# Will this change to a Trainium2 kernel pass its check?

The kernel runs 3 model parts in a row (electra, cnx2, lstm) on the 8 cores of one Trainium2 chip. It is written with Tile and Bass and kept as a source tree under src/, which a build step joins into one file. The check builds it, runs it in the instruction-level simulator with the race detector on, and compares the outputs with a reference. The source before the change passes.

## The change

~~~diff
--- a/src/common/stream.py
+++ b/src/common/stream.py
@@ -7,7 +7,7 @@
     return n
 class Stream:
     def __init__(self, env):
-        self.env, self.groups = env, {}
+        self.env, self.groups, self.vectors_later = env, {}, {}
         self.rings = [[env.tc.alloc_semaphore(f"stream_{k}_{n}") for n in range(RING)] for k in range(2)]
         self.turn = 0
     def load(self, loads, after=None, limit=LIMIT):
@@ -35,6 +35,7 @@
                 at += 1
             self.groups[key] = (loads[first:at], limit)
     def advance(self, key):
+        self.vectors(self.vectors_later.pop(key, ()))
         loads, limit = self.groups.pop(key, ((), 0))
         if loads:
             self.load(loads, self.env.tile(key)[:], limit)
--- a/src/schedule.py
+++ b/src/schedule.py
@@ -29,7 +29,8 @@
 def plan_loads(env):
     ll = l_load.loads(env)
     small, now = e_load.loads(env)
-    env.stream.vectors(small + c_load.vector_loads(env) + ll["small"])
+    env.stream.vectors(small)
+    env.stream.vectors_later = {"e_got_a": c_load.vector_loads(env), "c_edges": ll["small"][:5], "c_hall_0": ll["small"][5:]}
     env.stream.load(now)
     rest = c_load.loads(env, 0) + c_load.loads(env, 1) + ll["in"] + ll["back"] + ll["out"] + ll["up"] + ll["down"]
     sizes = {"e_got_a": 3.6, "c_edges": 1.2, "c_hall_0": 0.6, "c_sizes_0": 0.5, "c_got_0": 1.3, "c_hall_1": 0.6, "c_sizes_1": 0.5, "c_got_1": 0.7}
@@ -61,8 +62,8 @@
         c_load.edges(env)
         c_mlp.clear_edges(env)
         l_load.clear_pads(env)
+        open_first_round(env)
         plan_loads(env)
-        open_first_round(env)
         e_chain.run(env)
         c_chain.run(env)
         env.side.add("lstm prepare", l_load.prepare(env))
~~~

## Review

The change defers small vector loads to later keys and opens the first round before the loads are planned. How does src/common/stream.py issue its vector loads, and which semaphores and queues does it use?

~~~text
$ cat -n src/common/stream.py | sed -n '1,70p'
1	RING = 12
2	LIMIT = 4_000_000
3	def size(ap):
4	    n = 2
5	    for d in ap.shape:
6	        n *= d
7	    return n
8	class Stream:
9	    def __init__(self, env):
10	        self.env, self.groups = env, {}
11	        self.rings = [[env.tc.alloc_semaphore(f"stream_{k}_{n}") for n in range(RING)] for k in range(2)]
12	        self.turn = 0
13	    def load(self, loads, after=None, limit=LIMIT):
14	        nc, ring = self.env.nc, self.rings[self.turn % 2]
15	        self.turn += 1
16	        if after is not None:
17	            nc.sync.keepalive_nop([nc.sync.lower_ap(after)])
18	        sizes = [size(out) for _, out, _ in loads]
19	        done, over = {}, 0
20	        with self.env.tc.tile_critical(name=f"stream_{self.turn}", done=done):
21	            for n, (name, out, in_) in enumerate(loads):
22	                while over < n and (sum(sizes[over : n + 1]) > limit or n - over >= RING):
23	                    nc.sync.wait_ge(ring[over % RING], 16 * (over // RING + 1))
24	                    over += 1
25	                nc.sync.dma_start(out=out, in_=in_).then_inc(ring[n % RING], 16)
26	                done.setdefault((ring[n % RING], 16 * (n // RING + 1)), []).append(self.env.tile(name)[:])
27	    def vectors(self, loads):
28	        for _, out, in_ in loads:
29	            self.env.nc.gpsimd.dma_start(out=out, in_=in_)
30	    def plan(self, groups, loads):
31	        at = 0
32	        for k, (key, (total, limit)) in enumerate(groups.items()):
33	            first = at
34	            while at < len(loads) and (k == len(groups) - 1 or sum(size(out) for _, out, _ in loads[first : at + 1]) <= total):
35	                at += 1
36	            self.groups[key] = (loads[first:at], limit)
37	    def advance(self, key):
38	        loads, limit = self.groups.pop(key, ((), 0))
39	        if loads:
40	            self.load(loads, self.env.tile(key)[:], limit)
~~~

The change also edits src/schedule.py around plan_loads and the start of the chains. In what order does src/schedule.py run the stages, and where does open_first_round stand?

~~~text
$ cat -n src/schedule.py | sed -n '1,80p'
1	from src.cnx2 import chain as c_chain
2	from src.cnx2 import load as c_load
3	from src.cnx2 import mlp as c_mlp
4	from src.cnx2.config import PIECES, SHARDS as C_SHARDS
5	from src.cnx2.plan import PLAN as C_PLAN, STAGES as C_STAGES
6	from src.common import consts
7	from src.common.arena import Arena
8	from src.common.env import BF16
9	from src.common.exchange import Exchange
10	from src.common.stream import LIMIT, Stream
11	from src.common.warm import warm
12	from src.common.weave import Side
13	from src.electra import chain as e_chain
14	from src.electra import load as e_load
15	from src.electra.config import SHARDS as E_SHARDS
16	from src.electra.plan import PLAN as E_PLAN
17	from src.lstm import chain as l_chain
18	from src.lstm import load as l_load
19	from src.lstm import recur as l_recur
20	from src.lstm.config import CHUNKS, SHARDS as L_SHARDS, STEPS
21	from src.lstm.plan import PLAN as L_PLAN, STAGES as L_STAGES
22	SHARDS = E_SHARDS | C_SHARDS | L_SHARDS
23	ORDER = ["start", "c_load", "e_project", "e_attend_a", "e_rows_a", *C_STAGES[:-1], *L_STAGES, "end"]
24	PLAN = consts.PLAN | E_PLAN | C_PLAN | L_PLAN
25	LATE = {"e_attend_b": "c_up_0", "e_rows_b": "c_fold_1", "e_emit_a": "c_fold_1", "e_emit_b": "l_recur", "c_emit": "l_recur"}
26	def settle(plan):
27	    early = {"e_attend_b": "e_rows_a", "e_rows_b": "e_rows_a", "e_emit_a": "c_conv_0", "e_emit_b": "c_conv_0", "c_emit": "c_fold_1"}
28	    return {name: (shape, dtype, early.get(first, first), LATE.get(last, last)) for name, (shape, dtype, first, last) in plan.items()}
29	def plan_loads(env):
30	    ll = l_load.loads(env)
31	    small, now = e_load.loads(env)
32	    env.stream.vectors(small + c_load.vector_loads(env) + ll["small"])
33	    env.stream.load(now)
34	    rest = c_load.loads(env, 0) + c_load.loads(env, 1) + ll["in"] + ll["back"] + ll["out"] + ll["up"] + ll["down"]
35	    sizes = {"e_got_a": 3.6, "c_edges": 1.2, "c_hall_0": 0.6, "c_sizes_0": 0.5, "c_got_0": 1.3, "c_hall_1": 0.6, "c_sizes_1": 0.5, "c_got_1": 0.7}
36	    env.stream.plan({key: (mb * 1e6, LIMIT) for key, mb in sizes.items()} | {"l_xin": (0, 300_000)}, rest)
37	def open_first_round(env):
38	    y0 = env.dram["y0"] = env.nc.dram_tensor("y0_rows", [640, 512], BF16)
39	    names = ["e_got_a", "c_edges", "e_got_b", "c_hall_0", "c_sizes_0", "c_got_0", "c_hall_1", "c_sizes_1", "c_got_1"]
40	    env.exchange.open(3 + 2 * (2 * len(PIECES) + 1) + 1, [env.tile(n)[:] for n in names] + [y0[:, :]])
41	def open_second_round(env):
42	    y1 = env.dram["y1"] = env.nc.dram_tensor("y1_rows", [384, 768], BF16)
43	    y2 = env.dram["y2"] = env.nc.dram_tensor("y2_rows", [384, 1536], BF16)
44	    names = ["l_xin", "l_trail", "l_rows", *(f"l_{t}_{i}" for i in range(len(CHUNKS)) for t in ("all_stats", "hin", "hall"))]
45	    env.exchange.open(3 + STEPS + 1 + sum(4 if steps == 1 else 6 for _, steps in CHUNKS), [env.tile(n)[:] for n in names] + [env.dram["y0"][:, :], y1[:, :], y2[:, :]], stream="lstm")
46	def next_round(env):
47	    env.exchange.close()
48	    open_second_round(env)
49	    l_recur.share(env, 0)
50	def run(env, stack):
51	    nc, tc = env.nc, env.tc
52	    env.arena = Arena(tc, stack, settle(PLAN), ORDER)
53	    print("SBUF bytes per partition:", env.arena.used)
54	    env.exchange, env.stream, env.side = Exchange(env), Stream(env), Side()
55	    env.next_round = lambda: next_round(env)
56	    with tc.manual_schedule():
57	        e_load.first(env)
58	        consts.make(env)
59	        warm(env, 11)
60	        env.ranks = {"sync": nc.sync.partition_id(), "vector": nc.vector.partition_id(), "gpsimd": nc.gpsimd.partition_id()}
61	        c_load.edges(env)
62	        c_mlp.clear_edges(env)
63	        l_load.clear_pads(env)
64	        plan_loads(env)
65	        open_first_round(env)
66	        e_chain.run(env)
67	        c_chain.run(env)
68	        env.side.add("lstm prepare", l_load.prepare(env))
69	        l_chain.run(env)
70	        env.exchange.close()
~~~

Lines 27 to 29 of src/common/stream.py put vector loads on the gpsimd queue; open_first_round at lines 37 to 40 of src/schedule.py uses env.exchange.open. Where are advance and the keys called in src?

~~~text
$ grep -rnE 'advance\(|\.vectors|next_round|exchange\.(open|close)|stream\.' src
src/electra/chain.py:30:    env.stream.advance("e_got_a")
src/electra/chain.py:46:    env.stream.advance("c_edges")
src/electra/plan.py:3:from src.common.vectors import rows_plan
src/cnx2/chain.py:15:        env.stream.advance(f"c_hall_{b}")
src/cnx2/chain.py:26:        env.stream.advance(f"c_sizes_{b}")
src/cnx2/chain.py:31:        env.stream.advance(f"c_got_{b}")
src/cnx2/chain.py:40:            env.next_round()
src/cnx2/plan.py:4:from src.common.vectors import rows_plan
src/schedule.py:32:    env.stream.vectors(small + c_load.vector_loads(env) + ll["small"])
src/schedule.py:33:    env.stream.load(now)
src/schedule.py:36:    env.stream.plan({key: (mb * 1e6, LIMIT) for key, mb in sizes.items()} | {"l_xin": (0, 300_000)}, rest)
src/schedule.py:40:    env.exchange.open(3 + 2 * (2 * len(PIECES) + 1) + 1, [env.tile(n)[:] for n in names] + [y0[:, :]])
src/schedule.py:45:    env.exchange.open(3 + STEPS + 1 + sum(4 if steps == 1 else 6 for _, steps in CHUNKS), [env.tile(n)[:] for n in names] + [env.dram["y0"][:, :], y1[:, :], y2[:, :]], stream="lstm")
src/schedule.py:46:def next_round(env):
src/schedule.py:47:    env.exchange.close()
src/schedule.py:55:    env.next_round = lambda: next_round(env)
src/schedule.py:70:        env.exchange.close()
src/common/stream.py:37:    def advance(self, key):
src/common/env.py:22:    next_round: Any = None
src/lstm/chain.py:10:    env.stream.advance("l_xin")
src/lstm/tail.py:4:from src.common.vectors import column
src/lstm/plan.py:2:from src.common.vectors import rows_plan
~~~

src/schedule.py line 40 calls env.exchange.open with a list of tiles and y0. What does src/common/exchange.py do when it opens a round?

~~~text
$ cat -n src/common/exchange.py | sed -n '1,80p'
1	from contextlib import ExitStack
2	from src.common.env import GROUPS
3	class Exchange:
4	    def __init__(self, env):
5	        self.env, self.stack, self.round, self.taken = env, None, None, 0
6	    def open(self, sems, landings, stream=None):
7	        self.stack, self.taken = ExitStack(), 0
8	        self.round = self.stack.enter_context(self.env.tc.collective(replica_groups=GROUPS, shared_outs=landings, sems=sems, stream=stream))
9	    def close(self):
10	        assert self.taken == len(self.round.sems), (self.taken, len(self.round.sems))
11	        self.stack.close()
12	        self.round = None
13	    def send(self, pairs, landing, **pattern):
14	        sem, total = self.round.sems[self.taken], 0
15	        self.taken += 1
16	        for out, in_ in pairs:
17	            total += self.round.remote_dma_broadcast_einops(out, in_, remote_sem=sem, **pattern)
18	        self.round.wait_inc(sem, total, acquire=[landing])
19	    def gather(self, out, in_, pattern, landing=None, **how):
20	        self.send([(out, in_)], out if landing is None else landing, repeat=pattern, **how)
21	    def scatter(self, out, in_, pattern, landing=None, **how):
22	        self.send([(out, in_)], out if landing is None else landing, rearrange=pattern, **how)
~~~

The list ll["small"] is cut at index 5 by the change. Which loads does src/lstm/load.py put into it, and into which tiles?

~~~text
$ cat -n src/lstm/load.py | sed -n '1,80p'
1	import concourse.bass as bass
2	from src.common import vectors
3	from src.common.env import ALU
4	from src.lstm.config import BANKS, D, GATES, GROUPS, KT, OWN, SEQ, WIDE, XK
5	from src.lstm.plan import HID
6	def mine(env, weight, gate=0):
7	    return weight[:, bass.ds(env.ranks["sync"] * OWN + gate * D, OWN)]
8	def by_unit(name, tile, weight):
9	    rows = weight.rearrange("(r k u) c -> k r u c", r=8, k=KT)
10	    return [(name, tile[:, k], rows[k]) for k in range(KT)]
11	def loads(env):
12	    i = {n.removeprefix("lstm_"): v for n, v in env.ins.items() if n.startswith("lstm_")}
13	    t, at = env.tile, bass.ds(env.ranks["gpsimd"] * OWN, OWN)
14	    w_in = []
15	    for g in range(GATES):
16	        for name, lo in (("l_in", 0), ("l_in2", 768)):
17	            w_in.append((name, t(name)[:, :, g, :], mine(env, i["w_in"][lo : lo + 768, :], g).rearrange("(k p) c -> p k c", p=128)))
18	    small = [("l_bin", t("l_bin")[:], i["b_in"][:].rearrange("(g c) -> g c", c=D).unsqueeze(0)[:, :, at])]
19	    for name, source in (("l_h", "h0"), ("l_c0", "c0")):
20	        for j in range(GROUPS):
21	            small.append((name, t(name)[j * SEQ : (j + 1) * SEQ, :WIDE], i[source][:, j * WIDE : (j + 1) * WIDE]))
22	    small += vectors.loads(env, "l_hid", HID)
23	    small += [(a, t(a)[:], i[b][:].unsqueeze(0)) for a, b in (("l_bo", "b_o"), ("l_bdown", "b_mdown"))]
24	    small += [(a, t(a)[:], i[b][:].unsqueeze(0).broadcast_to([128, OWN])) for a, b in (("l_g", "g_m"), ("l_b", "b_m"))]
25	    back = [load for g in range(GATES) for load in by_unit("l_back", t("l_back")[:, :, g, :], mine(env, i["w_back"][:, :], g))]
26	    out = by_unit("l_wo", t("l_wo")[:], i["w_o"][:, :])
27	    up = by_unit("l_up", t("l_up")[:], i["w_mup"][:, :])
28	    wide = i["w_mdown"][:, :].rearrange("(k p) c -> p k c", p=128)
29	    down = [("l_down", t("l_down")[:, k : k + 4], wide[:, k : k + 4]) for k in range(0, 24, 4)]
30	    return {"in": w_in, "small": small, "back": back, "out": out, "up": up, "down": down}
31	def clear_pads(env):
32	    env.nc.gpsimd.memset(env.tile("l_h")[:, WIDE:], 0.0)
33	def prepare(env):
34	    nc = env.nc
35	    vectors.turn(env, "l_hid", BANKS["prepare"])
36	    nc.vector.tensor_copy(env.tile("l_gc")[:, 1], env.tile("l_c0")[:])
37	    yield
38	    for k in range(XK):
39	        nc.vector.tensor_tensor(env.tile("l_in")[:, k], env.tile("l_in")[:, k], env.tile("l_in2")[:, k], ALU.add)
40	        yield
~~~

The key e_got_a is advanced at line 30 of src/electra/chain.py, c_edges at line 46. What stands around those two lines, and which side tasks are added or drained before them?

~~~text
$ cat -n src/electra/chain.py | sed -n '1,80p'
1	from src.cnx2 import load as c_load
2	from src.cnx2 import window as c_window
3	from src.common.warm import warm
4	from src.common.weave import run_all
5	from src.electra import attend, emit, load, project, rows
6	from src.electra.config import FIRST, PARTS, SECOND
7	def attend_b(env):
8	    run_all(attend.weights(env, SECOND))
9	    yield
10	    yield from attend.mix(env, SECOND)
11	    attend.send(env, SECOND)
12	    yield
13	def rest_of_b(env):
14	    yield from rows.project_out(env, SECOND)
15	    yield from rows.mlp(env, SECOND)
16	def run(env):
17	    side = env.side
18	    project.project(env)
19	    scores = attend.row_max(env, FIRST)
20	    for _ in range(FIRST.tiles):
21	        next(scores)
22	    project.project_v(env)
23	    run_all(scores)
24	    load.prepare_vectors(env)
25	    run_all(attend.weights(env, FIRST))
26	    for part in PARTS:
27	        project.residual(env, part)
28	    run_all(attend.mix(env, FIRST))
29	    attend.send(env, FIRST)
30	    env.stream.advance("e_got_a")
31	    scores = attend.row_max(env, SECOND)
32	    for _ in range(SECOND.tiles):
33	        next(scores)
34	    load.prepare_bias(env)
35	    out = rows.project_out(env, FIRST)
36	    next(out)
37	    run_all(out)
38	    run_all(scores)
39	    side.add("electra attend b", attend_b(env))
40	    side.add("cnx2 vectors", c_load.prepare_vectors(env))
41	    side.add("cnx2 diagonals 0", c_load.diagonals(env, 0))
42	    for k, _ in enumerate(rows.mlp(env, FIRST)):
43	        side.go("cnx2 vectors" if k < 2 else "cnx2 diagonals 0", k < 4)
44	    c_window.own_columns(env, env.tile("e_yT_a")[:])
45	    emit.hand_over(env, FIRST)
46	    env.stream.advance("c_edges")
47	    side.finish("cnx2 vectors", "cnx2 diagonals 0")
48	    side.go("electra attend b")
49	    c_load.prepare_bias(env, 0)
50	    warm(env, 6)
51	    side.add("electra b", rest_of_b(env))
52	    c_window.window(env)
~~~

The keys c_hall_b, c_sizes_b and c_got_b are advanced in src/cnx2/chain.py. Which steps of that chain start the side tasks, and where is next_round?

~~~text
$ cat -n src/cnx2/chain.py | sed -n '1,80p'
1	from src.cnx2 import conv, fold, load, mlp, window
2	from src.cnx2.config import PIECES
3	from src.common.warm import pace, warm
4	from src.electra import emit as e_emit
5	from src.electra.config import FIRST
6	def run(env):
7	    side = env.side
8	    side.add("cnx2 diagonals 1", load.diagonals(env, 1))
9	    side.add("electra emit a", e_emit.emit(env, FIRST))
10	    norm = conv.start(env, 0)
11	    for piece in PIECES:
12	        conv.conv(env, 0, norm, piece)
13	    for b in range(2):
14	        conv.share(env, b, norm)
15	        env.stream.advance(f"c_hall_{b}")
16	        if b == 0:
17	            window.residual(env)
18	            side.finish("electra attend b")
19	            side.go("cnx2 diagonals 1", 2)
20	            warm(env, 4)
21	        else:
22	            fold.residual(env)
23	            side.go("electra b", 2)
24	            warm(env, 5)
25	        mlp.up(env, b)
26	        env.stream.advance(f"c_sizes_{b}")
27	        side.go(*(("cnx2 diagonals 1", 2) if b == 0 else ("electra b", 3)))
28	        warm(env, 4)
29	        mlp.respond(env, b)
30	        mlp.down(env, b)
31	        env.stream.advance(f"c_got_{b}")
32	        if b == 0:
33	            side.go("electra emit a")
34	            side.finish("cnx2 diagonals 1")
35	            load.prepare_bias(env, 1)
36	            side.go("electra b", 1)
37	            norm = conv.start(env, 1)
38	            warm(env, 4)
39	        else:
40	            env.next_round()
41	            side.finish("electra b")
42	        for piece in PIECES:
43	            fold.fold(env, b, piece)
44	            if b == 0:
45	                conv.conv(env, 1, norm, piece)
~~~

The small list of src/lstm/load.py holds l_bin, then l_h and l_c0 pieces, l_hid, l_bo, l_bdown, l_g and l_b. How many groups are there, and what stages do the plans give to these tiles?

~~~text
$ grep -rnE '^GROUPS|^WIDE|^SEQ|l_h"|l_c0"|l_bin"|l_hid|l_bo"|l_bdown"|l_g"|l_b"|c_chan|c_hid|rows_plan|^STAGES|^CHUNKS|^HID|^CHANNEL' src
src/electra/config.py:26:CHANNEL = [(f"electra_{n}", 1) for n in ("b_o", "g_a", "b_a", "b_down", "g_m", "b_m")]
src/electra/plan.py:3:from src.common.vectors import rows_plan
src/electra/plan.py:5:PLAN = rows_plan("e_chan", CHANNEL, D, "start", "e_rows_b") | {
src/cnx2/config.py:13:CHANNEL = [(f"cnx2_{n}{b}", 7 if n == "taps" else 1) for b in "01" for n in ("taps", "g_a", "b_a", "b_down", "ls")]
src/cnx2/config.py:14:HID = [(f"cnx2_{n}{b}", 1) for b in "01" for n in ("b_up", "grn")]
src/cnx2/plan.py:4:from src.common.vectors import rows_plan
src/cnx2/plan.py:5:PLAN = rows_plan("c_chan", CHANNEL, C, "c_load", "c_fold_1") | rows_plan("c_hid", HID, MINE, "c_load", "c_fold_1")
src/cnx2/plan.py:38:STAGES = ["c_window", *(f"c_{s}_{b}" for b in "01" for s in ("conv", "up", "down", "fold")), "c_emit"]
src/cnx2/load.py:6:    return vectors.column(env, "c_chan", CHANNEL, f"cnx2_{name}", kind)
src/cnx2/load.py:8:    return vectors.column(env, "c_hid", HID, f"cnx2_{name}")
src/cnx2/load.py:10:    return vectors.loads(env, "c_chan", CHANNEL) + vectors.loads(env, "c_hid", HID)
src/cnx2/load.py:24:    vectors.turn(env, "c_chan", BANKS["prepare"])
src/cnx2/load.py:26:    vectors.turn(env, "c_hid", BANKS["prepare"])
src/common/vectors.py:3:def rows_plan(name, sources, width, first, last):
src/common/env.py:10:GROUPS = [list(range(CORES))]
src/lstm/recur.py:5:    env.nc.vector.transpose(hT, env.tile("l_h")[:])
src/lstm/recur.py:11:    nc, x, w_in, b_in = env.nc, env.tile("l_x"), env.tile("l_in"), env.tile("l_bin")
src/lstm/recur.py:25:    act, gc, tmp, h = env.tile("l_act"), env.tile("l_gc"), env.tile("l_tmp"), env.tile("l_h")
src/lstm/config.py:2:GROUPS, WIDE, SLIM = 4, 48, 16
src/lstm/config.py:5:HIDDEN, MINE = 3072, 384
src/lstm/config.py:21:CHUNKS = ((0, 4), (4, 4), (8, 3), (11, 1))
src/lstm/tail.py:20:        bias_row(env, out, SEQ, env.tile("l_bo")[:])
src/lstm/tail.py:35:    nc.vector.tensor_tensor(zn[:], zn[:], env.tile("l_g")[:n, :], ALU.mult)
src/lstm/tail.py:36:    nc.vector.tensor_tensor(t("znb")[:], zn[:], env.tile("l_b")[:n, :], ALU.add)
src/lstm/tail.py:46:        nc.scalar.activation(t("hid")[:, m, :], ups[:], ACT.Relu, bias=column(env, "l_hid", HID, "lstm_b_mup")[:, m : m + 1])
src/lstm/tail.py:54:    bias_row(env, ys[:], n, env.tile("l_bdown")[:])
src/lstm/plan.py:2:from src.common.vectors import rows_plan
src/lstm/plan.py:4:HID = [("lstm_b_mup", 1)]
src/lstm/plan.py:5:PLAN = rows_plan("l_hid", HID, MINE, "c_load", "l_tail")
src/lstm/plan.py:12:    "l_bin": ([1, GATES, OWN], BF16, "c_load", "l_recur"),
src/lstm/plan.py:14:    "l_bo": ([1, OWN], BF16, "c_load", "l_tail"),
src/lstm/plan.py:17:    "l_bdown": ([1, OWN], BF16, "c_load", "l_tail"),
src/lstm/plan.py:18:    "l_g": ([128, OWN], BF16, "c_load", "l_tail"),
src/lstm/plan.py:19:    "l_b": ([128, OWN], BF16, "c_load", "l_tail"),
src/lstm/plan.py:20:    "l_c0": ([128, WIDE], BF16, "c_load", "c_fold_1"),
src/lstm/plan.py:22:    "l_h": ([128, 64], BF16, "c_load", "l_recur"),
src/lstm/plan.py:40:        f"l_hid_{i}": ([128, HT, n], BF16, "l_recur", "l_tail"),
src/lstm/plan.py:45:STAGES = ["l_recur", "l_tail"]
src/lstm/load.py:18:    small = [("l_bin", t("l_bin")[:], i["b_in"][:].rearrange("(g c) -> g c", c=D).unsqueeze(0)[:, :, at])]
src/lstm/load.py:19:    for name, source in (("l_h", "h0"), ("l_c0", "c0")):
(46 lines in all)
~~~

The round opens as a tc.collective with shared_outs. Where does the library define that collective and its waits?

~~~text
$ grep -rnE 'def collective|shared_outs|class .*Collective|def wait_inc|def remote_dma_broadcast' lib/concourse
(library or docs, not printed)
~~~

The calls lie as follows: c_chan and c_hid are read in src/electra/chain.py after line 30, and l_bin and l_h load at line 46. Open hazards: landing tiles now allocated ahead of load tiles that may share bytes; gpsimd loads inside an open collective; the entry handshake ahead of loads. The grep pointed to lib/concourse/tile.py lines 603 and on. What does the collective context do on entry and which engine waits?

~~~text
$ cat -n lib/concourse/tile.py | sed -n '603,682p'
(library or docs, not printed)
~~~

Continuing in lib/concourse/tile.py: on which engine is the send triggered?

~~~text
$ cat -n lib/concourse/tile.py | sed -n '683,762p'
(library or docs, not printed)
~~~

lib/concourse/tile.py lines 603 to 762 say that ready signal and sends issue on Pool in order. The byte question is left: the landing tiles are named in src/schedule.py line 39. Which plan entries name start or c_load?

~~~text
$ grep -rnE '"start"|"c_load"' src
src/electra/plan.py:5:PLAN = rows_plan("e_chan", CHANNEL, D, "start", "e_rows_b") | {
src/electra/plan.py:6:    "e_x": ([128, KEYS, D], BF16, "start", "e_project"),
src/electra/plan.py:7:    "e_xT": ([128, K, ROWS], BF16, "start", "e_attend_b"),
src/electra/plan.py:8:    "e_wqk": ([128, K, 128], BF16, "start", "e_project"),
src/electra/plan.py:9:    "e_wv": ([128, K, 64], BF16, "start", "e_project"),
src/electra/plan.py:10:    "e_bqk": ([128, 1], BF16, "start", "e_project"),
src/electra/plan.py:11:    "e_bqk32": ([128, 1], F32, "start", "e_project"),
src/electra/plan.py:12:    "e_bv": ([1, 64], BF16, "start", "e_project"),
src/electra/plan.py:13:    "e_q": ([65, ROWS], BF16, "start", "e_attend_b"),
src/electra/plan.py:14:    "e_k": ([65, ROWS], BF16, "start", "e_attend_b"),
src/electra/plan.py:15:    "e_v": ([128, KEYS, 65], BF16, "start", "e_attend_b"),
src/electra/plan.py:16:    "e_wo": ([128, K, D], BF16, "start", "e_rows_b"),
src/electra/plan.py:17:    "e_up": ([128, K, HIDDEN], BF16, "start", "e_rows_b"),
src/electra/plan.py:18:    "e_down": ([128, KH, D], BF16, "start", "e_rows_b"),
src/electra/plan.py:19:    "e_bup_rows": ([KH, 128], BF16, "start", "e_rows_a"),
src/electra/plan.py:20:    "e_bup": ([128, KH], F32, "start", "e_rows_b"),
src/electra/plan.py:21:    "e_bsum": ([128, K], F32, "start", "e_rows_b"),
src/electra/plan.py:30:        f"e_got_{p.name}": ([p.each, HEADS, 64], BF16, "start", rows),
src/cnx2/plan.py:5:PLAN = rows_plan("c_chan", CHANNEL, C, "c_load", "c_fold_1") | rows_plan("c_hid", HID, MINE, "c_load", "c_fold_1")
src/cnx2/plan.py:7:    "c_edges": ([128, 10, 2 * 4 * HALO], BF16, "start", "c_window"),
src/cnx2/plan.py:8:    "c_mask": ([128, PADDED], BF16, "c_load", "c_up_0"),
src/cnx2/plan.py:9:    "c_bls": ([128, CT, 2], F32, "c_load", "c_fold_1"),
src/cnx2/plan.py:16:        f"c_diag_{b}": ([128, CT * TAPS, 128], BF16, "c_load", conv),
src/cnx2/plan.py:17:        f"c_up_{b}": ([128, CT, MINE], BF16, "c_load", up),
src/cnx2/plan.py:18:        f"c_down_{b}": ([128, HT, C], BF16, "c_load", down),
src/cnx2/plan.py:22:        f"c_hall_{b}": ([128, 8, CT, OWN], BF16, "start", up),
src/cnx2/plan.py:23:        f"c_mlp_{b}": ([128, HT, PADDED], BF16, "c_load" if b == "0" else up, down),
src/cnx2/plan.py:26:        f"c_sizes_{b}": ([128, 8, HT], F32, "start", down),
src/cnx2/plan.py:30:        f"c_got_{b}": ([128, 8, CT, win], BF16, "start", fold),
src/schedule.py:23:ORDER = ["start", "c_load", "e_project", "e_attend_a", "e_rows_a", *C_STAGES[:-1], *L_STAGES, "end"]
src/common/warm.py:3:PLAN = {"junk": ([128, 512], BF16, "start", "end"), "tick": ([128, 2], BF16, "start", "end")}
src/common/consts.py:5:    "ident": ([128, 128], BF16, "start", "end"),
src/common/consts.py:6:    "ident32": ([128, 128], F32, "start", "end"),
src/common/consts.py:7:    "ones32": ([128, 128], F32, "start", "end"),
src/common/consts.py:8:    "half": ([128, 1], F32, "start", "end"),
src/common/consts.py:9:    "minus_half": ([128, 1], F32, "start", "end"),
src/common/consts.py:10:    "ones": ([128, 128], BF16, "start", "end"),
src/lstm/plan.py:5:PLAN = rows_plan("l_hid", HID, MINE, "c_load", "l_tail")
src/lstm/plan.py:9:    "l_in": ([128, XK, GATES, OWN], BF16, "c_load", "l_recur"),
src/lstm/plan.py:10:    "l_in2": ([128, XK, GATES, OWN], BF16, "c_load", "c_fold_1"),
(53 lines in all)
~~~

The printed plan entries show no tile that ends at start or c_load, and each of the nine landings in src/schedule.py line 39 starts at start, so none follows a load tile in time. Another open point is the critical section that src/common/stream.py opens, now after the round is open. The section body in lines 21 to 26 uses nc.sync, so that point stays open with low weight. Does the changed kernel pass the check?

## Verdict

1. The round opens before the loads are planned; c_chan and c_hid rows load at e_got_a, l_bin and l_h at c_edges, and the remaining small LSTM loads at c_hall_0, each through gpsimd.
2. Bytes: the nine landings start at "start" in both plans, and plan_loads still names the load tiles at one point, though l_h exists before it, from l_load.clear_pads. The printed plan entries show no tile ending before c_load. No reuse is seen.
3. Reads: the e_got_a key (src/electra/chain.py line 30) precedes c_chan and c_hid preparation (lines 40 to 47). l_h and l_bin are traced at line 46, before next_round (src/cnx2/chain.py line 40). l_c0 and l_hid are traced at line 15 of that file, before lstm prepare. Each consumer is traced after its writer, so Tile can give it a wait.
4. The slice at 5 takes l_bin and four l_h loads (GROUPS is 4); the other slice takes the rest, so no load is lost.
5. Queue: late loads follow a send on Pool. The send waits on peers' ready signals, which are now earlier, so no cycle is seen.
6. Semaphores: the stream rings keep their section order and counts; gpsimd loads use none of them.
7. Still open: critical entry and the first send's ring reset against ordinary loads. src already runs critical sections inside the open round, and the earlier version had Pool loads ahead of the first send; this does not prove safety. The kernel likely passes.

Forecast: passes.

## The check

~~~text
tile_stack_electra_cnx2_lstm.py: 36 modules, 1251 lines
Relative error of output 0 in the simulator: 2.749e-03
Relative error of output 1 in the simulator: 4.247e-03
Relative error of output 2 in the simulator: 5.148e-03
1 passed
~~~

## What the pass rests on

The check passed, and the point most at stake is that each deferred load is traced before its reader. src/electra/chain.py lines 42 and 43 call side.go before the c_edges key at line 46. Does src/common/weave.py run the first part of the cnx2 vectors task there?

~~~text
$ cat -n src/common/weave.py | sed -n '1,60p'
1	DONE = object()
2	def run_all(stage):
3	    for _ in stage:
4	        pass
5	class Side:
6	    def __init__(self):
7	        self.stages = {}
8	    def add(self, name, stage):
9	        assert name not in self.stages, name
10	        self.stages[name] = stage
11	    def go(self, name, quanta=1):
12	        for _ in range(quanta):
13	            if name not in self.stages:
14	                return
15	            if next(self.stages[name], DONE) is DONE:
16	                del self.stages[name]
17	    def finish(self, *names):
18	        for name in names:
19	            while name in self.stages:
20	                self.go(name)
21	    def share(self, names, quanta):
22	        for name in names:
23	            while quanta and name in self.stages:
24	                self.go(name)
25	                quanta -= 1
26	    def race(self):
27	        while self.stages:
28	            for name in reversed([*self.stages]):
29	                self.go(name)
~~~

The vectors are turned through flip, called at src/common/vectors.py line 20. Which engine reads the row tile in src/common/transposes.py, and into what does it write?

~~~text
$ cat -n src/common/transposes.py | sed -n '1,40p'
1	from src.common.env import BF16
2	def flip(env, out, blocks, banks, copy, rows=None):
3	    nc = env.nc
4	    n, width = blocks[0].shape
5	    ps = env.arena.turn(banks, [width, len(blocks), n + n % 2], BF16, name="flip")
6	    for k, block in enumerate(blocks):
7	        nc.tensor.transpose(ps[:, k, :n], block, env.tile("ident")[:n, :n])
8	    copy(out, ps[:, :, :n])
~~~

The number of steps of the first MLP decides how often side.go runs at line 43 of src/electra/chain.py. Where does src/electra/rows.py yield?

~~~text
$ grep -rnE 'def |yield' src/electra/rows.py
8:def tiles(env, part):
10:def project_out(env, part):
21:    yield
24:    yield
27:def mlp(env, part):
37:        yield
43:            yield
51:    yield
~~~

Side.go in src/common/weave.py runs one step per quantum, and flip in src/common/transposes.py line 7 reads the row tile on nc.tensor; mlp yields at lines 37, 43 and 51 of src/electra/rows.py. So the cnx2 vectors task reads c_chan_rows before line 46 of src/electra/chain.py. What happens if its load waits for the c_edges key?

The safety rests on the key e_got_a, which traces the c_chan and c_hid row loads at src/electra/chain.py line 30, before side.go at line 43 starts prepare_vectors. With both loads under c_edges, traced at line 46, the nc.tensor transposes in flip read c_chan_rows first. No write precedes them, so the load can at most wait for them, and the kernel should fail on a read of unwritten SBUF.

~~~diff
--- a/src/schedule.py
+++ b/src/schedule.py
@@ -30,7 +30,7 @@
     ll = l_load.loads(env)
     small, now = e_load.loads(env)
     env.stream.vectors(small)
-    env.stream.vectors_later = {"e_got_a": c_load.vector_loads(env), "c_edges": ll["small"][:5], "c_hall_0": ll["small"][5:]}
+    env.stream.vectors_later = {"c_edges": c_load.vector_loads(env) + ll["small"][:5], "c_hall_0": ll["small"][5:]}
     env.stream.load(now)
     rest = c_load.loads(env, 0) + c_load.loads(env, 1) + ll["in"] + ll["back"] + ll["out"] + ll["up"] + ll["down"]
     sizes = {"e_got_a": 3.6, "c_edges": 1.2, "c_hall_0": 0.6, "c_sizes_0": 0.5, "c_got_0": 1.3, "c_hall_1": 0.6, "c_sizes_1": 0.5, "c_got_1": 0.7}
~~~

Likely a bad read: a transpose on the tensor engine should read c_chan_rows uninitialized, reported either by the simulator on the workers or already by the build, with likely no deadlock and no race detector message.

~~~text
tile_stack_electra_cnx2_lstm.py: 36 modules, 1251 lines
E   concourse.bass_interp.WorkerFailure: Worker process crashed during simulation: 1 (exit code 1), 2 (exit code 1), 3 (exit code 1), 4 (exit code 1), 5 (exit code 1), 6 (exit code 1), 7 (exit code 1), 8 (exit code 1)
E   Worker 1 raised bass_rust.NonfiniteError: flip_6_633 has 16896 nan elements, 100%
E   caused by RuntimeError: in instruction I-640: OpDebugInfo(OpDebugInfoData { op_name: None, tensorizer_id: None, filename: Some("tile_stack_electra_cnx2_lstm.py"), lineno: Some(145), bass_funcname: Some("common_transposes__flip"), kernel_name: Some("test_tile_stack_electra_cnx2_lstm:timed_kernel"), 
E   (The other workers' errors are in this exception's `raised`, and on stderr.)
1 failed
~~~

## Why

In the changed kernel, advance("e_got_a") at src/electra/chain.py line 30 traces the gpsimd loads of c_chan_rows and c_hid_rows before side.go at line 43 starts the cnx2 vectors task, and the check passed. With only these loads moved to c_edges, advanced at line 46, the transposes in flip were traced ahead of them. All eight workers crashed; worker 1 raised NonfiniteError, with flip_6_633 100% NaN in an instruction from flip. The runs do not isolate the earlier opening of the round or the delayed LSTM loads.

The forecast of the failing run slipped on the failing read: it named an uninitialized read of c_chan_rows, and worker 1 reported NaN in flip_6_633.

In these runs the kernel passed with the c_chan row loads traced before their transposes, and failed with them traced after.

Read before the verdict: src/common/stream.py:1-70, src/schedule.py:1-80, src/common/exchange.py:1-80, src/lstm/load.py:1-80, src/electra/chain.py:1-80, src/cnx2/chain.py:1-80, lib/concourse/tile.py:603-682, lib/concourse/tile.py:683-762.
